# Will this change to a Trainium2 kernel pass its check?

The kernel runs 4 model parts in a row (aimv2, gmlpb, mamba370, rnnt) on the 8 cores of one Trainium2 chip. It is written with Tile and Bass and kept as a source tree under src/, which a build step joins into one file. The check builds it, runs it in the instruction-level simulator with the race detector on, and compares the outputs with a reference. The source before the change passes.

## The change

~~~diff
--- a/src/aimv2/plan.py
+++ b/src/aimv2/plan.py
@@ -23,13 +23,13 @@
         "w_dn1": Buf([128, HT, 512], BF16, "m_out", "end"),
         "hid_ab": Buf([128, HT, 2, 96], BF16, "a_mlp", "end"),
         "act_ab": Buf([128, 2, 96], F32, "a_mlp", "a_mlp", 3),
-        "w_guC": Buf([128, 2, DK, 352], BF16, "g_out", "r_mlp"),
-        "w_dnC": Buf([128, 3, 1024], BF16, "g_out", "end"),
+        "w_guC": Buf([128, 2, DK, 352], BF16, "g_spat", "r_mlp"),
+        "w_dnC": Buf([128, 3, 1024], BF16, "g_spat", "end"),
         "h2_c_all": Buf([128, DK, 512], BF16, "m_in", "r_mlp"),
-        "act_c": Buf([128, 512], F32, "g_out", "end", 2),
-        "hid_c": Buf([128, 3, 512], BF16, "g_out", "end"),
-        "part_c": Buf([128, 8, DK, 64], BF16, "m_out", "end"),
-        "sums_c": Buf([128, 8, DK, 64], BF16, "r_rec", "end"),
+        "act_c": Buf([128, 512], F32, "m_mix", "end", 2),
+        "hid_c": Buf([128, 3, 512], BF16, "m_mix", "end"),
+        "part_c": Buf([128, 8, DK, 64], BF16, "m_mix", "end"),
+        "sums_c": Buf([128, 8, DK, 64], BF16, "m_out", "end"),
     }
     for i, (_, n) in enumerate(LOADS):
         b[f"w_gu{i}"] = Buf([128, 2, DK, 128 * n], BF16, "a_norm", "a_mlp")
--- a/src/mamba370/mix.py
+++ b/src/mamba370/mix.py
@@ -1,6 +1,6 @@
 from src.common.arena import BF16
 from src.common.env import ACT, ALU
-from src.common.tables import LOG_EXP, use
+from src.common.tables import EXP_TANH, use
 from src.common.tokens import by_owner, seq_views
 from src.mamba370.config import E, MYH, REST, T, TILES
 class Mix:
@@ -50,7 +50,7 @@
         env, nc = self.env, self.env.nc
         self.run, self.arg, self.link = {}, {}, {}
         accs = [env.bank(c, [128, T]) for c in range(2)]
-        use(env, LOG_EXP)
+        use(env, EXP_TANH)
         for h in range(2):
             self.masked(h, 2 + h % 2)
         self.fade(0)
@@ -61,6 +61,7 @@
                 self.fade(h + 1)
             if h + 2 < MYH:
                 self.masked(h + 2, 2 + h % 2)
+            env.background("c", 4)
             self.product(h, accs[h // 2][E * (h % 2) : E * (h % 2) + E])
             if h % 2:
                 c = h // 2
--- a/src/rnnt/recur.py
+++ b/src/rnnt/recur.py
@@ -29,7 +29,6 @@
         nc.vector.tensor_tensor(out=trail[:, :, i, :], in0=d[:], in1=n[:], op=ALU.add)
         nc.vector.tensor_tensor(out=state[:], in0=d[:], in1=n[:], op=ALU.add)
         old = state[:]
-        bg("y2", 1)
-        bg("c", 1)
+        bg("y2" if i < 5 else "rest" if i < 8 else "c", 1)
     return trail
 
--- a/src/schedule.py
+++ b/src/schedule.py
@@ -50,26 +50,24 @@
             bg.add("m", mamba.prm.prepare())
             bg("m", 5)
             gmlpb.spatial()
+            aimv2.tp.load()
             gmlpb.finish()
-            aimv2.tp.load()
-            mamba.prm.load_out(0, 4)
+            mamba.prm.load_out(0, 8)
             bg.finish("m")
             mamba.enter()
-            bg("c", 1)
-            warm(env, 6, 0)
+            bg("c", 2)
             mamba.scan()
-            bg("c", 1)
-            gmlpb.emit()
-            mamba.prm.load_out(4, 16)
+            mamba.prm.load_out(8, 16)
             rnnt.prm.load()
             for _ in mamba.prm.prepare_out(0, 16):
                 pass
-            bg("c", 4)
+            bg("c", 8)
             mamba.finish()
+            bg("c", 1)
+            gmlpb.emit()
             bg("rest", 1)
             rnnt.prm.fetch("w_o", "w_mup", "w_mdown")
             aimv2.mlp.load_down(1)
-            bg("c", 1)
             bg.add("y2", mamba.rest())
             rnnt.recur()
             store(env, "ab", 0)
~~~

## Review

The change moves buffer lifetimes, background steps and a table set. What order of phases and steps does src/schedule.py hold before the change?

~~~text
$ cat -n src/schedule.py | sed -n '1,80p'
1	from concourse import mybir
2	from src.aimv2 import mlp_tp
3	from src.aimv2 import plan as aimv2_plan
4	from src.aimv2.emit import store
5	from src.aimv2.stages import Aimv2
6	from src.common import consts, vectors
7	from src.common.background import Background
8	from src.common.env import Env
9	from src.common.exchange import Exchange
10	from src.common.sends import Outbox
11	from src.common.stream import Stream
12	from src.common.warm import warm
13	from src.gmlpb import plan as gmlpb_plan
14	from src.gmlpb.stages import Gmlpb
15	from src.mamba370 import plan as mamba_plan
16	from src.mamba370.stages import Mamba
17	from src.rnnt import plan as rnnt_plan
18	from src.rnnt.stages import Rnnt
19	E = mybir.EngineType
20	STAGES = "start a_norm a_qkv a_att a_oproj a_mlp g_in g_spat g_out m_in m_mix m_out r_in r_rec r_mlp end".split()
21	REMOTE = "got_ab got_c h2_ab part_got0 part_got1 g_side_all g_got m_h_all m_y1T_all m_got".split()
22	def run(tc, ins, outs):
23	    bufs = consts.BUFS | aimv2_plan.bufs() | gmlpb_plan.bufs() | mamba_plan.bufs() | rnnt_plan.bufs()
24	    with Env(tc, ins, outs, STAGES, bufs) as env:
25	        env.stream, env.background = Stream(env), Background()
26	        env.outbox = [Outbox(env, i) for i in range(4)]
27	        bg = env.background
28	        env.boxes = mlp_tp.boxes(env)
29	        env.exchange = Exchange(env, REMOTE, [o.box for o in env.outbox] + env.boxes, 20)
30	        with env.exchange.open(), tc.manual_schedule(engines={E.PE, E.Activation, E.DVE, E.SP}):
31	            vectors.clear_rows(env, ("aimv2", "gmlpb", "mamba", "rnnt", "long_row", "short_row", "tiny_row"))
32	            env.consts = consts.Consts(env)
33	            aimv2, gmlpb, mamba, rnnt = Aimv2(env), Gmlpb(env), Mamba(env), Rnnt(env)
34	            aimv2.attend(gmlpb.prm.load_pos)
35	            aimv2.cross()
36	            gmlpb.prm.load()
37	            stores = list(gmlpb.prm.turn_pos(range(4), (4, 5, 6, 7)))
38	            for keep in stores + list(gmlpb.prm.turn_pos((4, 5), (4, 5))):
39	                keep()
40	            gmlpb.prm.sort_pos()
41	            gmlpb.prm.vec.turn(6)
42	            warm(env, 12, 6)
43	            bg.add("g", gmlpb.prm.gains(3))
44	            aimv2.feed_forward(gmlpb.prm.load_in)
45	            env.stream.hold(aimv2.mlp.last)
46	            gmlpb.prm.load_out()
47	            mamba.prm.load()
48	            gmlpb.norm()
49	            gmlpb.project(aimv2.first_rows)
50	            bg.add("m", mamba.prm.prepare())
51	            bg("m", 5)
52	            gmlpb.spatial()
53	            gmlpb.finish()
54	            aimv2.tp.load()
55	            mamba.prm.load_out(0, 4)
56	            bg.finish("m")
57	            mamba.enter()
58	            bg("c", 1)
59	            warm(env, 6, 0)
60	            mamba.scan()
61	            bg("c", 1)
62	            gmlpb.emit()
63	            mamba.prm.load_out(4, 16)
64	            rnnt.prm.load()
65	            for _ in mamba.prm.prepare_out(0, 16):
66	                pass
67	            bg("c", 4)
68	            mamba.finish()
69	            bg("rest", 1)
70	            rnnt.prm.fetch("w_o", "w_mup", "w_mdown")
71	            aimv2.mlp.load_down(1)
72	            bg("c", 1)
73	            bg.add("y2", mamba.rest())
74	            rnnt.recur()
75	            store(env, "ab", 0)
76	            env.outbox[1].store([lambda t: t[:, :]])
77	            rnnt.finish()
78	            for name in ("c", "rest"):
79	                bg.finish(name)
80	            env.outbox[2].store([lambda t: t[:, :]])
~~~

The phase order up to line 80 is visible on lines 34 to 80 of src/schedule.py, with background names "c", "g", "m", "rest" and "y2". How does src/aimv2/plan.py place and bound the tiles of the moved group?

~~~text
$ cat -n src/aimv2/plan.py | sed -n '1,60p'
1	from src.aimv2.config import DK, E, HEADS, HT, LOADS, PARTS, T, TILES
2	from src.common import vectors
3	from src.common.arena import BF16, F32, Buf
4	def bufs():
5	    b = {
6	        "x": Buf([128, 1024], BF16, "start", "a_norm", 10),
7	        "xn": Buf([128, 1024], BF16, "a_norm", "a_norm", 4),
8	        "x_sq": Buf([128, 1024], BF16, "a_norm", "a_norm", 2),
9	        "g_a16": Buf([128, DK], BF16, "start", "a_norm"),
10	        "g_a": Buf([128, DK], F32, "start", "a_norm"),
11	        "x_rs": Buf([128, 2], F32, "start", "a_norm", 4),
12	        "hT": Buf([128, DK, T], BF16, "a_norm", "a_att"),
13	        "w_qkv": Buf([128, 3, DK, E], BF16, "start", "a_att"),
14	        "qT": Buf([128, T], BF16, "a_qkv", "a_mlp"),
15	        "kT": Buf([128, T], BF16, "a_qkv", "a_mlp"),
16	        "v": Buf([128, TILES, E], BF16, "a_qkv", "a_mlp"),
17	        "att_p": Buf([128, T], BF16, "a_att", "a_mlp", 2),
18	        "att_pt": Buf([128, TILES, 128], BF16, "a_att", "a_mlp", 2),
19	        "att_s": Buf([128, 4], F32, "a_att", "a_mlp", 4),
20	        "att_o": Buf([128, E], BF16, "a_att", "a_mlp", 2),
21	        "w_o": Buf([128, HEADS, 1024], BF16, "a_norm", "m_in"),
22	        "w_dn0": Buf([128, HT, 512], BF16, "a_norm", "a_mlp"),
23	        "w_dn1": Buf([128, HT, 512], BF16, "m_out", "end"),
24	        "hid_ab": Buf([128, HT, 2, 96], BF16, "a_mlp", "end"),
25	        "act_ab": Buf([128, 2, 96], F32, "a_mlp", "a_mlp", 3),
26	        "w_guC": Buf([128, 2, DK, 352], BF16, "g_out", "r_mlp"),
27	        "w_dnC": Buf([128, 3, 1024], BF16, "g_out", "end"),
28	        "h2_c_all": Buf([128, DK, 512], BF16, "m_in", "r_mlp"),
29	        "act_c": Buf([128, 512], F32, "g_out", "end", 2),
30	        "hid_c": Buf([128, 3, 512], BF16, "g_out", "end"),
31	        "part_c": Buf([128, 8, DK, 64], BF16, "m_out", "end"),
32	        "sums_c": Buf([128, 8, DK, 64], BF16, "r_rec", "end"),
33	    }
34	    for i, (_, n) in enumerate(LOADS):
35	        b[f"w_gu{i}"] = Buf([128, 2, DK, 128 * n], BF16, "a_norm", "a_mlp")
36	    for part, att, o, up, end in (("ab", "a_att", "a_oproj", "a_mlp", "end"), ("c", "a_att", "a_mlp", "m_in", "end")):
37	        n = PARTS[part][0]
38	        b |= {
39	            f"x_own_{part}": Buf([n, 1024], BF16, "a_norm", "a_att"),
40	            f"xT_{part}": Buf([128, DK, n], BF16, "a_norm" if part == "ab" else "a_att", up),
41	            f"mix_{part}": Buf([128, HEADS, n], BF16, att, up),
42	            f"got_{part}": Buf([128, HEADS, n], BF16, "start", up),
43	            f"x2_{part}": Buf([128, DK, n], F32, o, end),
44	            f"xg_{part}": Buf([128, DK, n], BF16, o, up),
45	            f"sq_{part}": Buf([128, DK, n], BF16, o, up),
46	            f"rs_{part}": Buf([128, n], F32, o, up),
47	            f"h2_{part}": Buf([128, 2, DK, n] if part == "ab" else [128, DK, n], BF16, "start" if part == "ab" else o, up),
48	            f"y0T_{part}": Buf([128, DK, n], BF16, "a_mlp" if part == "ab" else "r_rec", end),
49	        }
50	        for half in range(2):
51	            if part == "ab":
52	                born, dies = ("a_mlp", "g_in") if half == 0 else ("m_out", "end")
53	                b |= {f"part_own{half}": Buf([128, 4, 96], F32, born, dies), f"part_peer{half}": Buf([128, 4, 96], F32, born, dies)}
54	                b[f"part_got{half}"] = Buf([128, 4, 96], F32, "start", dies)
55	            b[f"y0_{part}{half}"] = Buf([n, 512], BF16, "g_in" if part == "ab" else "r_in", "end")
56	    return b | vectors.bufs("aimv2", 8, "start", "a_att", "a_mlp")
~~~

Which files does src/ hold, for the arena, the background and the "c" part?

~~~text
$ wc -l src/*
    1 src/NAME
   89 src/aimv2/attention.py
   10 src/aimv2/config.py
   17 src/aimv2/emit.py
   66 src/aimv2/mlp.py
   51 src/aimv2/mlp_tp.py
   77 src/aimv2/norm_in.py
   26 src/aimv2/oproj.py
   56 src/aimv2/plan.py
   51 src/aimv2/qkv.py
   67 src/aimv2/stages.py
  206 src/build.py
   53 src/common/arena.py
   15 src/common/background.py
   33 src/common/consts.py
   22 src/common/env.py
   31 src/common/exchange.py
   28 src/common/norms.py
    7 src/common/rows.py
   28 src/common/sends.py
   14 src/common/shards.py
   30 src/common/stream.py
    6 src/common/tables.py
   15 src/common/tokens.py
   26 src/common/vectors.py
    4 src/common/warm.py
    5 src/gmlpb/config.py
   13 src/gmlpb/out.py
   46 src/gmlpb/params.py
   29 src/gmlpb/plan.py
   29 src/gmlpb/project.py
   15 src/gmlpb/spatial.py
   45 src/gmlpb/stages.py
    6 src/main.py
    9 src/mamba370/config.py
    9 src/mamba370/conv.py
   19 src/mamba370/decay.py
    9 src/mamba370/emit.py
   68 src/mamba370/mix.py
   20 src/mamba370/norm_in.py
   32 src/mamba370/out.py
   67 src/mamba370/params.py
   44 src/mamba370/plan.py
   35 src/mamba370/project.py
   47 src/mamba370/stages.py
    5 src/rnnt/config.py
   19 src/rnnt/drive.py
    9 src/rnnt/emit.py
   34 src/rnnt/mlp.py
   26 src/rnnt/params.py
   25 src/rnnt/plan.py
   34 src/rnnt/recur.py
   13 src/rnnt/stages.py
   84 src/schedule.py
 1825 total
~~~

src/aimv2/plan.py gives each tile a first and last stage; y0T_c (line 48) still begins at r_rec and y0_c0/y0_c1 (line 55) at r_in. In src/aimv2/mlp_tp.py, which step uses which tile?

~~~text
$ cat -n src/aimv2/mlp_tp.py | sed -n '1,51p'
1	from concourse import bass
2	from src.aimv2.config import DK, TP, TP_TILES
3	from src.aimv2.mlp import silu_times
4	from src.common.arena import BF16
5	from src.common.env import ALU
6	from src.common.tokens import C, CORES
7	def boxes(env):
8	    return [env.nc.dram_tensor(n, [CORES, 128, DK, C], BF16) for n in ("h2_c_box", "part_c_box")]
9	class MlpTp:
10	    def __init__(self, env):
11	        self.env = env
12	    def load(self):
13	        env, ins = self.env, self.env.ins
14	        self.w, self.w_dn = env.tile("w_guC"), env.tile("w_dnC")
15	        cols = bass.ds(env.pid * TP, TP)
16	        env.stream.weights(self.w, *((self.w[:, j], ins[f"aimv2_w_{key}"][:, cols].rearrange("(k p) h -> p k h", p=128)) for j, key in enumerate(("gate", "up"))))
17	        for m, (h0, n) in enumerate(TP_TILES):
18	            env.stream.load(self.w_dn[:n, m, :], ins["aimv2_w_down"][bass.ds(env.pid * TP + h0, n), :])
19	    def run(self, x2, h2):
20	        env, nc = self.env, self.env.nc
21	        box, back = env.boxes
22	        flat = env.tile("h2_c_all")[:].rearrange("p a b -> p (a b)").rearrange("p (r k n) -> p r k n", r=CORES, k=DK)
23	        env.exchange.broadcast(box[:], h2[:], repeat="R p k n -> S R p k n")
24	        env.stream.load(flat.rearrange("p r k n -> p r (k n)"), box[:].rearrange("r p k n -> p r (k n)"))
25	        yield
26	        hid = env.tile("hid_c")
27	        for m, (h0, n) in enumerate(TP_TILES):
28	            ps = [env.bank(b, [128, CORES, C]) for b in (4, 5)]
29	            for j in range(2):
30	                for k in range(DK):
31	                    nc.tensor.matmul(ps[j][:n], self.w[:, j, k, h0 : h0 + n], flat[:, :, k, :], start=k == 0, stop=k == DK - 1)
32	                    if k % 4 == 3:
33	                        yield
34	            silu_times(env, hid[:n, m, :], env.tile("act_c")[:n], *(p[:n].rearrange("p r c -> p (r c)") for p in ps))
35	            yield
36	        banks, part = env.banks([4, 5]), env.tile("part_c")
37	        for d in range(DK):
38	            ps = banks.tile([128, CORES, C])
39	            for m, (_, n) in enumerate(TP_TILES):
40	                nc.tensor.matmul(ps[:], self.w_dn[:n, m, 128 * d : 128 * d + 128], hid[:n, m, :], start=m == 0, stop=m == 2)
41	            nc.scalar.copy(out=part[:, :, d, :], in_=ps[:])
42	            yield
43	        sums, self.y0T = env.tile("sums_c"), env.tile("y0T_c")
44	        env.exchange.broadcast(back[:], part[:], rearrange="R p S d n -> S R p d n")
45	        env.stream.load(sums[:].rearrange("p r d n -> p r (d n)"), back[:].rearrange("r p d n -> p r (d n)"))
46	        yield
47	        ps = env.bank(4, [128, DK, C])
48	        for r in range(CORES):
49	            nc.tensor.matmul(ps[:], env.consts.ident[:], sums[:, r], start=r == 0, stop=r == CORES - 1)
50	        nc.vector.tensor_tensor(out=self.y0T[:], in0=ps[:], in1=x2[:], op=ALU.add)
51	        yield
~~~

mlp_tp.py uses PSUM banks 4 and 5 for every tile product (lines 28, 36, 47), with yields between matmuls of one accumulation group. How does src/common/arena.py place tiles from their first and last stages?

~~~text
$ cat -n src/common/arena.py | sed -n '1,53p'
1	from dataclasses import dataclass
2	from math import prod
3	from concourse import mybir
4	BF16, F32 = mybir.dt.bfloat16, mybir.dt.float32
5	LIMIT, BANK = 207 * 1024, 2048
6	@dataclass
7	class Buf:
8	    shape: list
9	    dtype: object
10	    born: str
11	    dies: str
12	    slots: int = 1
13	    @property
14	    def bytes(self):
15	        size = prod(self.shape[1:]) * (2 if self.dtype == BF16 else 4)
16	        return (size + 31) // 32 * 32 * self.slots
17	def first_fit(bufs, stages, key):
18	    at, done = {}, []
19	    for name, b in sorted(bufs.items(), key=key):
20	        lo, hi = stages.index(b.born), stages.index(b.dies)
21	        assert lo <= hi, name
22	        off = 0
23	        for o, size, l, h in sorted(done):
24	            if l <= hi and lo <= h and o < off + b.bytes and off < o + size:
25	                off = o + size
26	        at[name] = off
27	        done.append((off, b.bytes, lo, hi))
28	    return max(o + s for o, s, _, _ in done), at
29	def place(bufs, stages):
30	    span = lambda b: stages.index(b.dies) - stages.index(b.born) + 1
31	    keys = [lambda kv: (-kv[1].bytes, kv[0]), lambda kv: (-kv[1].bytes * span(kv[1]), kv[0]), lambda kv: (-span(kv[1]), -kv[1].bytes, kv[0])]
32	    keys += [lambda kv: (kv[1].bytes < 4096, -span(kv[1]), -kv[1].bytes, kv[0]), lambda kv: (kv[1].bytes < 8192, stages.index(kv[1].born), -kv[1].bytes, kv[0])]
33	    top, at = min((first_fit(bufs, stages, k) for k in keys), key=lambda r: r[0])
34	    assert top <= LIMIT, f"SBUF plan needs {top} of {LIMIT} bytes"
35	    return at
36	class Arena:
37	    def __init__(self, env, stages, bufs):
38	        self.bufs, self.at, self.count = bufs, place(bufs, stages), {}
39	        self.sbuf, self.psum = env.pool("arena"), env.psum_pool("banks")
40	    def tile(self, name, shape=None):
41	        b, n = self.bufs[name], self.count.get(name, 0)
42	        self.count[name] = n + 1
43	        off = self.at[name] + b.bytes // b.slots * (n % b.slots)
44	        return self.sbuf.tile(list(shape or b.shape), b.dtype, offset=off, name=f"{name}_{n}")
45	    def bank(self, i, shape, dtype=F32):
46	        n = self.count[i] = self.count.get(i, 0) + 1
47	        return self.psum.tile(list(shape), dtype, offset=BANK * i, name=f"bank{i}_{n}")
48	class Banks:
49	    def __init__(self, arena, banks):
50	        self.arena, self.banks, self.n = arena, list(banks), 0
51	    def tile(self, shape, dtype=F32):
52	        self.n += 1
53	        return self.arena.bank(self.banks[(self.n - 1) % len(self.banks)], shape, dtype)
~~~

The function place in arena.py refuses a plan above 207*1024 bytes (lines 5 and 34) and shares offsets only between disjoint stage spans. Which generators does src/aimv2/stages.py add under "c" and "rest", and in what order?

~~~text
$ cat -n src/aimv2/stages.py | sed -n '1,67p'
1	from src.aimv2.attention import in_background, pipelined
2	from src.aimv2.config import PARTS
3	from src.aimv2.emit import rows, send
4	from src.aimv2.mlp import Mlp
5	from src.aimv2.mlp_tp import MlpTp
6	from src.aimv2.norm_in import NormIn, own_x, own_xT
7	from src.aimv2.oproj import oproj
8	from src.aimv2.qkv import Qkv
9	from src.common.vectors import Vectors
10	class Aimv2:
11	    def __init__(self, env):
12	        self.env, ins = env, env.ins
13	        self.vec = Vectors(env, "aimv2", [("g_m", ins["aimv2_g_m"], 128)])
14	        self.qkv, self.mlp, self.tp = Qkv(env), Mlp(env), MlpTp(env)
15	    def attend(self, load_pos):
16	        env, qkv = self.env, self.qkv
17	        norm = NormIn(env, qkv)
18	        norm.load([0, 1])
19	        qkv.load_gain()
20	        for key, tiles in (("k", (2, 3)), ("q", (4, 5)), ("v", (6, 7, 8, 9))):
21	            qkv.load(key)
22	            norm.load(tiles)
23	        env.load_pid()
24	        own = {"ab": own_x(env, "ab")}
25	        self.vec.load()
26	        self.mlp.load_up(0, 2)
27	        self.w_o, self.got, self.mix = env.tile("w_o"), env.exchange.tiles["got_ab"], {p: env.tile(f"mix_{p}") for p in PARTS}
28	        env.stream.weights(self.w_o, (self.w_o[:], env.ins["aimv2_w_o"].rearrange("(k p) d -> p k d", p=128)))
29	        own["c"] = own_x(env, "c")
30	        load_pos()
31	        self.mlp.load_up(2, 3)
32	        self.mlp.load_down(0)
33	        self.xT = {}
34	        norm.run(lambda: self.xT.update(ab=own_xT(env, "ab", own["ab"], 0)))
35	        for n in pipelined(env, qkv, [(self.mix["ab"], i) for i in range(6)] + [(self.mix["c"], i) for i in (6, 7)]):
36	            if n == 6:
37	                env.exchange.broadcast(self.got[:], self.mix["ab"][:], rearrange="R p S k -> S p R k")
38	        self.xT["c"] = own_xT(env, "c", own["c"], 3)
39	        self.vec.turn(4)
40	    def cross(self):
41	        env = self.env
42	        self.x2, self.h2 = oproj(env, "ab", self.w_o, self.got, self.xT["ab"], self.vec, [0, 1], 2)
43	        env.exchange.swap(self.h2[:, 1], self.h2[:, 0])
44	        env.background.add("c", in_background(env, self.qkv, self.mix["c"], (8, 9)))
45	        env.background.add("c", self.rest_of_c())
46	    def feed_forward(self, then):
47	        self.env.y0T = self.mlp.run(self.h2, self.x2, then)
48	    def first_rows(self):
49	        self.env.y0_rows = rows(self.env, "ab", self.env.y0T, 0, 3)
50	        self.env.background.add("rest", self.rest())
51	    def rest(self):
52	        env = self.env
53	        send(env, "ab", env.y0_rows, 0)
54	        yield
55	        yield from self.mlp.project(1, (6, 7))
56	        send(env, "ab", rows(env, "ab", env.y0T, 1, 7), 1)
57	        yield
58	    def rest_of_c(self):
59	        env, got = self.env, self.env.exchange.tiles["got_c"]
60	        env.exchange.broadcast(got[:], self.mix["c"][:], rearrange="R p S k -> S p R k")
61	        yield
62	        x2, h2 = oproj(env, "c", self.w_o, got, self.xT["c"], self.vec, [4, 5], 6)
63	        yield
64	        yield from self.tp.run(x2, h2)
65	        for half in range(2):
66	            send(env, "c", rows(env, "c", self.tp.y0T, half, 5), half)
67	            yield
~~~

The "c" chain is in_background then rest_of_c (aimv2/stages.py lines 44 to 45). Which banks does src/mamba370/mix.py hold open where the change inserts four "c" steps per head?

~~~text
$ cat -n src/mamba370/mix.py | sed -n '1,68p'
1	from src.common.arena import BF16
2	from src.common.env import ACT, ALU
3	from src.common.tables import LOG_EXP, use
4	from src.common.tokens import by_owner, seq_views
5	from src.mamba370.config import E, MYH, REST, T, TILES
6	class Mix:
7	    def __init__(self, env, prm, proj, decay):
8	        self.env, self.prm, self.proj, self.decay = env, prm, proj, decay
9	        self.ut = proj.u[:, :, 3:]
10	        self.send, self.cb, self.vdt = (env.tile(f"m_{n}") for n in ("send", "cb", "vdt"))
11	    def pairs(self):
12	        nc, ut, cb = self.env.nc, self.ut, self.cb
13	        for b in range(TILES):
14	            ps, n = self.env.bank(6 + b % 2, [128, T]), T - 128 * b
15	            nc.tensor.matmul(ps[:, :n], ut[:, 2, 128 * b : 128 * b + 128], ut[:, 3, 128 * b :], start=True, stop=True)
16	            nc.vector.tensor_copy(out=cb[:, 128 * b : 128 * b + 128], in_=ps[:, :128])
17	            if b in REST:
18	                at, w = REST[b]
19	                nc.vector.tensor_copy(out=cb[:, at : at + w], in_=ps[:, 128:n])
20	    def values(self):
21	        nc = self.env.nc
22	        for b in range(TILES):
23	            ps = self.env.bank(6 + b % 2, [128, 2, 128], BF16)
24	            for c in range(2):
25	                nc.tensor.transpose(out=ps[:, c, :], in_=self.ut[:, c, 128 * b : 128 * b + 128], identity=self.env.consts.ident[:])
26	            dt = self.proj.dt[:, b, :].unsqueeze(2).to_broadcast([128, MYH, E])
27	            nc.vector.tensor_tensor(out=self.vdt[:, b].rearrange("p (h e) -> p h e", e=E), in0=ps[:].rearrange("p c (h e) -> p (c h) e", e=E), in1=dt, op=ALU.mult)
28	    def masked(self, h, bank):
29	        env, nc = self.env, self.env.nc
30	        self.run[h], self.arg[h] = self.decay.along(h, bank), env.tile("m_arg")
31	        for b in range(TILES):
32	            cut = slice(128 * b, 128 * b + 128)
33	            nc.vector.scalar_tensor_tensor(out=self.arg[h][:, cut], in0=self.run[h][:, cut], scalar=self.decay.minus_run[:, b, h : h + 1], in1=env.consts.causal[:], op0=ALU.add, op1=ALU.add)
34	    def fade(self, h):
35	        nc, fade = self.env.nc, self.env.tile("m_fade")
36	        nc.scalar.activation(out=fade[:, :T], in_=self.arg[h][:], func=ACT.Exp)
37	        for b, (at, n) in REST.items():
38	            nc.scalar.activation(out=fade[:, at : at + n], in_=self.run[h][:, T - n :], func=ACT.Exp, bias=self.decay.minus_run[:, b, h : h + 1])
39	        self.link[h] = fade
40	    def product(self, h, rows):
41	        nc, fade = self.env.nc, self.link[h]
42	        nc.vector.tensor_tensor(out=fade[:], in0=fade[:], in1=self.cb[:], op=ALU.mult)
43	        for b in range(TILES):
44	            val = self.vdt[:, b, E * h : E * h + E]
45	            nc.tensor.matmul(rows[:, 128 * b : 128 * b + 128], val, fade[:, 128 * b : 128 * b + 128], start=False, stop=b == TILES - 1)
46	            if b in REST:
47	                at, n = REST[b]
48	                nc.tensor.matmul(rows[:, T - n :], val, fade[:, at : at + n], start=False, stop=False)
49	    def heads(self):
50	        env, nc = self.env, self.env.nc
51	        self.run, self.arg, self.link = {}, {}, {}
52	        accs = [env.bank(c, [128, T]) for c in range(2)]
53	        use(env, LOG_EXP)
54	        for h in range(2):
55	            self.masked(h, 2 + h % 2)
56	        self.fade(0)
57	        for c in range(2):
58	            nc.tensor.matmul(accs[c][:], self.prm.skip[:, c, :], self.ut[:, c, :], start=True, stop=False)
59	        for h in range(MYH):
60	            if h + 1 < MYH:
61	                self.fade(h + 1)
62	            if h + 2 < MYH:
63	                self.masked(h + 2, 2 + h % 2)
64	            self.product(h, accs[h // 2][E * (h % 2) : E * (h % 2) + E])
65	            if h % 2:
66	                c = h // 2
67	                for out, view in zip(seq_views(self.send[:, c]), ("seq", "rest")):
68	                    nc.vector.tensor_tensor(out=out, in0=by_owner(accs[c][:], view), in1=by_owner(self.proj.gate[:, c, :], view), op=ALU.mult)
~~~

The inserted call runs once per head inside mix.py. Which constants DK, T, C, CORES, HT and TP does src/ define, so that the steps and bytes can be counted?

~~~text
$ grep -rnE '^[A-Z_0-9, ]+ = ' src
src/aimv2/config.py:2:T, D, DK = 1280, 1024, 8
src/aimv2/config.py:3:HEADS, E = 8, 128
src/aimv2/config.py:4:HID, HT, TP = 2816, 11, 352
src/aimv2/config.py:5:SCALE = 0.088388348
src/aimv2/config.py:6:CHUNKS = [(0, 512), (512, 512), (1024, 256)]
src/aimv2/config.py:7:TILES = T // 128
src/aimv2/config.py:8:PARTS = {"ab": (A + B, range(0, 6)), "c": (C, range(6, 10))}
src/aimv2/config.py:9:TP_TILES = [(0, 128), (128, 128), (256, 96)]
src/aimv2/config.py:10:LOADS = [(0, 4), (4, 4), (8, 3)]
src/aimv2/norm_in.py:9:DVE_SQUARES = (3, 7)
src/aimv2/mlp.py:5:N = 96
src/aimv2/mlp.py:6:COLS = 128 * HT
src/aimv2/attention.py:5:HALF = TILES // 2
src/schedule.py:19:E = mybir.EngineType
src/schedule.py:20:STAGES = "start a_norm a_qkv a_att a_oproj a_mlp g_in g_spat g_out m_in m_mix m_out r_in r_rec r_mlp end".split()
src/schedule.py:21:REMOTE = "got_ab got_c h2_ab part_got0 part_got1 g_side_all g_got m_h_all m_y1T_all m_got".split()
src/common/tokens.py:1:CORES = 8
src/common/tokens.py:2:A, B, C = 64, 32, 64
src/common/tokens.py:3:B0, C0 = CORES * A, CORES * (A + B)
src/common/tokens.py:4:SEQ = 60
src/common/sends.py:6:SP = mybir.EngineType.SP
src/common/sends.py:7:INCS = sum(get_cc_xor_peer_info(r, r).peer_dma_mask.bit_count() for r in range(1, CORES))
src/common/arena.py:4:BF16, F32 = mybir.dt.bfloat16, mybir.dt.float32
src/common/arena.py:5:LIMIT, BANK = 207 * 1024, 2048
src/common/stream.py:2:SYNC = mybir.DependencyInfo(mybir.DependencyClass.Sync, mybir.DependencyReason.DATA)
src/common/stream.py:3:RING, PIECE = 4, 320 * 1024
src/common/tables.py:1:LOG_EXP, EXP_TANH = "natural_log_exp_and_others", "exp_and_others"
src/common/tables.py:2:GELU, SILU, SIGMOID = "gelu_apprx_tanh_and_others", "silu_and_others", "sigmoid_and_others"
src/common/consts.py:3:LAST = "end"
src/common/consts.py:4:BUFS = {
src/common/env.py:4:ALU, ACT, AX = mybir.AluOpType, mybir.ActivationFunctionType, mybir.AxisListType
src/common/exchange.py:5:GROUP = [list(range(CORES))]
src/common/exchange.py:6:ARMS = 128
src/common/exchange.py:7:POOL = mybir.EngineType.Pool
src/common/shards.py:1:ALL = ("core_a", "core_b", "hbm")
src/gmlpb/config.py:1:T, D, DK = 768, 512, 4
src/gmlpb/config.py:2:HALF, MY, P = 1536, 192, 96
src/gmlpb/config.py:3:CT = HALF // P
src/gmlpb/config.py:4:TILES = T // 128
src/gmlpb/config.py:5:N = 96
(60 lines in all)
~~~

HT is 11. How many yields does in_background in src/aimv2/attention.py make, to line 89?

~~~text
$ cat -n src/aimv2/attention.py | sed -n '73,89p'
73	def in_background(env, qkv, mix, tiles):
74	    for i in tiles:
75	        b = Block(env, qkv, mix, i, 4, (7, 7))
76	        b.scores()
77	        b.top_of_row()
78	        yield
79	        b.exp()
80	        yield
81	        b.turn()
82	        yield
83	        b.values()
84	        b.inverse()
85	        b.divide()
86	        yield
87	        b.turn_back(b.ps[1])
88	        b.emit()
89	        yield
~~~

Counted: in_background gives 10 steps. How does src/aimv2/mlp.py compute silu_times and project?

~~~text
$ cat -n src/aimv2/mlp.py | sed -n '1,66p'
1	from concourse import bass
2	from src.aimv2.config import DK, HT, LOADS
3	from src.common.env import ACT, ALU
4	from src.common.tables import EXP_TANH, LOG_EXP, use
5	N = 96
6	COLS = 128 * HT
7	def silu_times(env, out, tmp, gate, up):
8	    nc = env.nc
9	    nc.scalar.activation(out=tmp, in_=gate, func=ACT.Tanh, scale=0.5)
10	    nc.vector.scalar_tensor_tensor(out=tmp, in0=tmp, scalar=1.0, in1=gate, op0=ALU.add, op1=ALU.mult)
11	    nc.vector.scalar_tensor_tensor(out=out, in0=tmp, scalar=0.5, in1=up, op0=ALU.mult, op1=ALU.mult)
12	class Mlp:
13	    def __init__(self, env):
14	        self.env, self.w, self.down = env, [], {}
15	    def load_up(self, first, last):
16	        env, at = self.env, (self.env.pid % 2) * COLS
17	        src = [env.ins[f"aimv2_w_{n}"] for n in ("gate", "up")]
18	        for i in range(first, last):
19	            m0, n = LOADS[i]
20	            w = env.tile(f"w_gu{i}")
21	            env.stream.weights(w, *((w[:, j], src[j][:, bass.ds(at + 128 * m0, 128 * n)].rearrange("(k p) h -> p k h", p=128)) for j in range(2)))
22	            self.w += [(w, m) for m in range(n)]
23	    def load_down(self, half):
24	        w, at = self.env.tile(f"w_dn{half}"), (self.env.pid % 2) * COLS
25	        src = self.env.ins["aimv2_w_down"][bass.ds(at, COLS), 512 * half : 512 * half + 512]
26	        self.env.stream.weights(w, (w[:], src.rearrange("(h p) d -> p h d", p=128)))
27	        self.down[half] = w
28	    def run(self, h2, x2, then):
29	        env, nc, banks = self.env, self.env.nc, self.env.banks([0, 1])
30	        self.hid, self.y0T, self.x2 = env.tile("hid_ab"), env.tile("y0T_ab"), x2
31	        use(env, EXP_TANH)
32	        for m, (w, i) in enumerate(self.w):
33	            ps = banks.tile([128, 2, 2, N])
34	            for j in range(2):
35	                for k in range(DK):
36	                    ins = nc.tensor.matmul(ps[:, j], w[:, j, k, 128 * i : 128 * i + 128], h2[:, :, k, :], start=k == 0, stop=k == DK - 1)
37	            if m == 0:
38	                env.stream.hold(ins)
39	                then()
40	            env.background("c", 0 if m == 0 else 2 if m + 1 == HT else 1)
41	            env.background("g", 1)
42	            silu_times(env, self.hid[:, m], env.tile("act_ab")[:], ps[:, 0], ps[:, 1])
43	        use(env, LOG_EXP)
44	        env.background.finish("g")
45	        for _ in self.project(0, (2, 3)):
46	            pass
47	        return self.y0T
48	    def project(self, half, banks):
49	        env, nc = self.env, self.env.nc
50	        accs = [env.bank(b, [128, 2, 2, N]) for b in banks]
51	        for m in range(HT):
52	            for d in range(4):
53	                nc.tensor.matmul(accs[d // 2][:, d % 2], self.down[half][:, m, 128 * d : 128 * d + 128], self.hid[:, m], start=m == 0 and d % 2 == 0, stop=m == HT - 1 and d % 2 == 1)
54	            if m == HT // 2:
55	                yield
56	        mine, theirs, got = env.tile(f"part_own{half}"), env.tile(f"part_peer{half}"), env.exchange.tiles[f"part_got{half}"]
57	        for j, acc in enumerate(accs):
58	            cut = slice(2 * j, 2 * j + 2)
59	            (nc.scalar.copy if j else nc.vector.tensor_copy)(out=theirs[:, cut], in_=acc[:, :, 1])
60	        env.exchange.swap(got[:], theirs[:])
61	        for j, acc in enumerate(accs):
62	            cut, at = slice(2 * j, 2 * j + 2), 4 * half + 2 * j
63	            nc.vector.tensor_tensor(out=mine[:, cut], in0=acc[:, :, 0], in1=self.x2[:, at : at + 2], op=ALU.add)
64	        yield
65	        self.last = nc.vector.tensor_tensor(out=self.y0T[:, 4 * half : 4 * half + 4], in0=mine[:], in1=got[:], op=ALU.add)
66	        yield
~~~

mlp.py line 40 takes 0, then 1 nine times, then 2 "c" steps for HT 11. Counted: in_background gives 10 steps and mlp.py line 40 takes 11, so bg("c", 2) runs oproj and the h2 exchange, and 4 steps per head follow. In src/rnnt/plan.py, what are the stages of the tiles on lines 1 to 12 that could share bytes with y0T_c?

~~~text
$ cat -n src/rnnt/plan.py | sed -n '1,25p'
1	from src.common import vectors
2	from src.common.arena import BF16, F32, Buf
3	from src.rnnt.config import D, DK, HID, HT, SEQS, STEPS, T
4	def bufs():
5	    b = vectors.bufs("rnnt", 32, "g_in", "r_in", "end")
6	    for key, k, n, born, dies in (("w_in", DK, 1536, "g_out", "r_in"), ("w_back", DK, 1536, "g_out", "r_rec"), ("w_o", DK, D, "m_out", "end"), ("w_mup", DK, HID, "m_out", "end"), ("w_mdown", HT, D, "m_out", "end")):
7	        b[f"r_{key}"] = Buf([128, k, n], BF16, born, dies)
8	    for key in ("state", "r", "z", "n", "d"):
9	        b[f"r_{key}"] = Buf([128, DK, SEQS], F32, "r_rec", "r_rec", 2)
10	    for gate in "rz":
11	        b[f"r_drive_{gate}"] = Buf([128, 2, STEPS, DK, SEQS], BF16, "r_in", "r_rec")
12	    return b | {
13	        "r_h0": Buf([SEQS, D], BF16, "g_out", "r_in"),
14	        "r_h0T": Buf([128, DK, SEQS], BF16, "r_in", "r_rec"),
15	        "r_trail": Buf([128, DK, STEPS, SEQS], BF16, "r_rec", "end"),
16	        "r_x": Buf([128, DK, T], F32, "r_mlp", "end"),
17	        "r_xb": Buf([128, DK, T], BF16, "r_mlp", "r_mlp"),
18	        "r_h": Buf([128, DK, T], BF16, "r_mlp", "r_mlp"),
19	        "r_hid": Buf([128, HT, T], BF16, "r_mlp", "end"),
20	        "r_ln_c": Buf([128, DK, T], BF16, "r_mlp", "r_mlp"),
21	        "r_ln_sq": Buf([128, DK, T], BF16, "r_mlp", "r_mlp"),
22	        "r_ln_rs": Buf([128, T], F32, "r_mlp", "r_mlp"),
23	        "y3T": Buf([128, DK, T], BF16, "r_mlp", "end"),
24	        "y3": Buf([T, D], BF16, "r_mlp", "end"),
25	    }
~~~

Counted: 27 "c" yields end in the single step after mamba.finish, while y0T_c is taken inside bg("c", 8), before r_rec. Its offset decides. Working by hand through the keys of arena.py, the fifth key gives the lowest top and puts y0T_c likely at 104448, inside r_w_in (102400 to 114688, stages g_out to r_in). Does src/rnnt/drive.py read r_w_in after the y0T_c write, and with which DVE work behind its matmuls?

~~~text
$ cat -n src/rnnt/drive.py | sed -n '1,19p'
1	from src.common.env import ALU
2	from src.rnnt.config import DK, SEQS, STEPS, T
3	def drive(env, prm):
4	    nc, out = env.nc, {}
5	    for gate, g0, bank in (("r", 0, 1), ("n", 8, 2), ("z", 4, 3)):
6	        ps = env.bank(bank, [128, DK, T])
7	        for g in range(DK):
8	            cut = slice(128 * (g0 + g), 128 * (g0 + g) + 128)
9	            for k in range(DK):
10	                nc.tensor.matmul(ps[:, g, :], prm.w_in[:, k, cut], env.y2T[:, k, :T], start=k == 0, stop=False)
11	            nc.tensor.matmul(ps[:, g, :], prm.b_in[:, cut], env.consts.pick[:, 3, :T], start=False, stop=True)
12	        if gate == "n":
13	            out[gate] = ps
14	            continue
15	        part = out[gate] = env.tile(f"r_drive_{gate}")
16	        by_step = ps[:].rearrange("p k (i j) -> p i k j", i=STEPS)
17	        nc.scalar.copy(out=part[:, 0], in_=by_step)
18	        nc.vector.tensor_tensor(out=part[:, 1], in0=by_step, in1=part[:, 0], op=ALU.subtract)
19	    return out
~~~

src/rnnt/drive.py line 10 reads r_w_in, and line 18 queues DVE work behind it. Does the check stop on y0T_c sharing bytes with r_w_in?

## Verdict

1. The change moves the "c" chain earlier. It gives w_guC, w_dnC, part_c and sums_c earlier births, and act_c and hid_c a later one (g_out to m_mix). y0T_c keeps r_rec (plan.py line 48).
2. Tables: silu_times needs Tanh (mlp.py line 9); mix.py now selects EXP_TANH, and fade needs Exp. Closed.
3. Banks: heads hold 0 to 3, "c" uses 4 and 5 (mlp_tp.py lines 28, 36, 47). Closed.
4. Counts: the mlp takes 11 steps, 10 of them in_background. After that 2+16+8+1=27 steps reach the y0T_c write; part_c starts at the sixteenth head step, sums_c in bg("c", 8). Closed.
5. y0T_c is taken at mlp_tp.py line 43 inside bg("c", 8) and written after mamba.finish, before r_in. Formerly schedule.py gave the chain only 7 steps between the aimv2 mlp and rnnt.recur (lines 58, 61, 67, 72), so these steps came in recur or later. Nothing now keeps it apart from tiles dying at r_in.
6. Hand placement by arena.py lines 17 to 35: the fifth key likely wins. y0T_c likely falls at 104448, inside r_w_in, 102400 to 114688, which drive.py line 10 reads later. The first key does not put it there.
7. Heaviest risk: the y0T_c write likely waits for the release of r_w_in by later matmuls, which stand behind it: deadlock. The library's overlap rule, the exchange and the stream queue were not read and stay open.

Forecast: deadlock.

## The check

~~~text
tile_stack_aimv2_gmlpb_mamba370_rnnt.py: 52 modules, 1670 lines
E   concourse.bass_interp.DeadlockException: Deadlock detected!
E   Tile y0T_c_0_2787 (needed by I-2892, InstTensorTensor from src/aimv2/mlp_tp.py:50) is waiting for a slot of tag 'offset=104448 bytes=1024 bufs=1 align_bytes=32' of pool 'arena' (bufs=1); live tiles on the bytes of that tag's free slots: r_w_in_0_2713.
E   Tile bank2_14_3525 (needed by I-3526, InstMatmult from src/rnnt/drive.py:10) is waiting for a slot of tag 'offset=4096 bytes=2048 bufs=1 align_bytes=32' of pool 'banks' (bufs=1); all of that tag's slots are held by bank2_13_3495.
E   If the tiles on a line above must be live at the same time, raise bufs= for their tag or give some of them another tag.
E   If tiles on the same bytes must be live at the same time, give one of them other bytes, for example with offset= or a larger ring window.
Core 0 deadlocked waiting for tile slot y0T_c_0_2787 (space=SB, bytes=131072, tag=Some("offset=104448 bytes=1024 bufs=1 align_bytes=32_arena_95")) in I-2892
Core 0 deadlocked waiting for tile slot bank2_14_3525 (space=PSUM, bytes=262144, tag=Some("offset=4096 bytes=2048 bufs=1 align_bytes=32_banks_98")) in I-3526
(cores stuck: [0]; every core's waits and its program are in check.log)
1 failed
~~~

## Finding the cause

The check stopped in Tile's scheduler: y0T_c at offset 104448 waits for live r_w_in, as traced, and a tile of bank2 waits too. Does a birth at m_out for y0T_c, the stage sums_c already has, remove the wait?

Tile's scheduler names y0T_c_0_2787, offset 104448, 1024 bytes, needed by the add at src/aimv2/mlp_tp.py:50, waiting for the bytes of live r_w_in_0_2713. The change in src/schedule.py runs bg("c", 8) before mamba.finish and one more "c" step behind it. With the 16 head steps, these bring the chain to the y0T_c write before the rnnt drive, whose matmuls at src/rnnt/drive.py:10 read r_w_in. src/aimv2/plan.py line 48 still gives y0T_c the birth r_rec, while r_w_in dies at r_in, so first_fit in src/common/arena.py lines 24 to 25 lets them share bytes. The add waits for matmuls that come later, and bank2_14_3525, needed by such a matmul, waits for bank2_13_3495, likely because the work that frees it stands behind the blocked add.

~~~diff
--- a/src/aimv2/plan.py
+++ b/src/aimv2/plan.py
@@ -45,7 +45,7 @@
             f"sq_{part}": Buf([128, DK, n], BF16, o, up),
             f"rs_{part}": Buf([128, n], F32, o, up),
             f"h2_{part}": Buf([128, 2, DK, n] if part == "ab" else [128, DK, n], BF16, "start" if part == "ab" else o, up),
-            f"y0T_{part}": Buf([128, DK, n], BF16, "a_mlp" if part == "ab" else "r_rec", end),
+            f"y0T_{part}": Buf([128, DK, n], BF16, "a_mlp" if part == "ab" else "m_out", end),
         }
         for half in range(2):
             if part == "ab":
~~~

The plan likely still fits below 211968 bytes, since y0T_c needs 1024 bytes. It then shares no bytes with r_w_in, the build likely finds no cycle, and the check likely passes with the early "c" steps kept.

~~~text
tile_stack_aimv2_gmlpb_mamba370_rnnt.py: 52 modules, 1670 lines
Relative error of output 0 in the simulator: 3.546e-03
Relative error of output 1 in the simulator: 5.655e-03
Relative error of output 2 in the simulator: 7.380e-03
Relative error of output 3 in the simulator: 8.676e-03
1 passed
~~~

## Why

The changes to src/schedule.py and src/mamba370/mix.py bring the "c" chain to the y0T_c add (src/aimv2/mlp_tp.py line 50) before rnnt.recur, while src/aimv2/plan.py line 48 still gives y0T_c the birth r_rec. The tile r_w_in dies at r_in, so src/common/arena.py may give both the same bytes. Tile's scheduler reported y0T_c at offset 104448 waiting for live r_w_in, and bank2_14_3525, needed by src/rnnt/drive.py line 10, waiting for bank2_13_3495. Moving the birth of y0T_c to m_out, with nothing else altered, made the check pass; no run isolates what held bank2_13_3495. In these runs, the kernel deadlocked where y0T_c was taken before its declared first stage, on bytes of a live tile, and passed where its declared birth was no later than its use.

Read before the verdict: src/schedule.py:1-80, src/aimv2/plan.py:1-60, src/aimv2/mlp_tp.py:1-51, src/common/arena.py:1-53, src/aimv2/stages.py:1-67, src/mamba370/mix.py:1-68, src/aimv2/attention.py:73-89, src/aimv2/mlp.py:1-66, src/rnnt/plan.py:1-25, src/rnnt/drive.py:1-19.
